# Will this change to a Trainium2 kernel pass its check?

The kernel runs 3 model parts in a row (internvit, dcn, santa) on the 8 cores of one Trainium2 chip. It is written with Tile and Bass and kept as a source tree under src/, which a build step joins into one file. The check builds it, runs it in the instruction-level simulator with the race detector on, and compares the outputs with a reference. The source before the change passes.

## The change

~~~diff
--- a/src/common/norm.py
+++ b/src/common/norm.py
@@ -1,10 +1,24 @@
+from src.common.pe import accumulate
 from src.common.types import ACT, ALU, P
+def statistics(k, f, st, x, n, *ready):
+    f.dve.wait(*ready)
+    width = x.shape[1] // n
+    for i in range(n):
+        ins = k.nc.vector.bn_stats(st[:, i, :], x[:, i * width : (i + 1) * width])
+    return f.dve.tick(ins)
+def aggregate(k, f, mv, parts):
+    for out, part in zip(mv, parts, strict=True):
+        ins = k.nc.vector.bn_aggr(out, part)
+    return f.dve.tick(ins)
+def inverse_root(k, f, rs, var, eps, ready, scale=1.0):
+    nc = k.nc
+    f.act.wait(ready)
+    m = f.act.tick(nc.scalar.activation(rs, var, ACT.Ln, bias=eps[:], scale=scale))
+    f.act.wait(m)
+    return f.act.tick(nc.scalar.activation(rs, rs, ACT.Exp, scale=-0.5))
 def column_sums(k, f, out, x, ready):
     f.pe.wait(ready)
-    n = x.shape[1]
-    for j in range(n):
-        ins = k.nc.tensor.matmul(out, k.c.ones[:], x[:, j, :], start=j == 0, stop=j == n - 1)
-    return f.pe.tick(ins)
+    return f.pe.tick(accumulate(k, out, ((k.c.ones[:], x[:, j, :]) for j in range(x.shape[1]))))
 def center(k, f, c, x, sums, width, sq, helper, *ready):
     nc, n = k.nc, x.shape[1]
     f.dve.wait(*ready)
@@ -14,10 +28,4 @@
     if helper is f.act:
         return cm, f.act.tick(nc.scalar.activation(sq[:], c[:], ACT.Square))
     return cm, helper.tick(nc.gpsimd.tensor_tensor(sq[:], c[:], c[:], ALU.mult))
-def inverse_root(k, f, rs, sums, width, eps, ready):
-    nc = k.nc
-    f.act.wait(ready)
-    m = f.act.tick(nc.scalar.activation(rs[:], sums, ACT.Ln, bias=eps[:], scale=1.0 / width))
-    f.act.wait(m)
-    return f.act.tick(nc.scalar.activation(rs[:], rs[:], ACT.Exp, scale=-0.5))
 
--- a/src/common/pe.py
+++ b/src/common/pe.py
@@ -1,4 +1,16 @@
 from src.common.types import P
+def accumulate(k, out, terms, **flags):
+    terms = list(terms)
+    for i, (lhs, rhs) in enumerate(terms):
+        ins = k.nc.tensor.matmul(out, lhs, rhs, start=i == 0, stop=i == len(terms) - 1, **flags)
+    return ins
+def turn(k, out, src, exact=False):
+    ident = k.c.identf if exact else k.c.ident
+    for o, s in zip(out, src, strict=True):
+        ins = k.nc.tensor.transpose(o, s, ident[:])
+    return ins
+def blocks(ap, n, size=P):
+    return [ap[:, i * size : (i + 1) * size] for i in range(n)]
 def warm(k, bank, n):
     for _ in range(n):
         ins = k.nc.tensor.matmul(bank[:, 0:P], k.c.ones[:], k.c.ones[:], start=True, stop=True)
--- a/src/dcn/cross0.py
+++ b/src/dcn/cross0.py
@@ -1,11 +1,11 @@
 import concourse.bass as bass
 from src.dcn import config as cfg
 from src.dcn import weights
+from src.common.pe import accumulate
 from src.common.types import ACT, ALU, BF16, P
 def product(k, f, bank, w, rhs, n):
     for m in range(2):
-        for j in range(n):
-            ins = k.nc.tensor.matmul(bank[:, m, :], w[:, j, m * P : (m + 1) * P], rhs(j), start=j == 0, stop=j == n - 1)
+        ins = accumulate(k, bank[:, m, :], ((w[:, j, m * P : (m + 1) * P], rhs(j)) for j in range(n)))
     return f.pe.tick(ins)
 def four(ap):
     return ap.rearrange("p (r q) -> p r q", r=4)
@@ -44,8 +44,7 @@
             bank = pp[g // 2][:, g % 2, :].rearrange("p (m q) -> p m q", m=2)
             for m in range(2):
                 c = (2 * g + m) * P
-                for j in range(2):
-                    ins = nc.tensor.matmul(bank[:, m, :], w[:, j, c : c + P], self.h1[:, j, :], start=j == 0, stop=j == 1)
+                ins = accumulate(k, bank[:, m, :], ((w[:, j, c : c + P], self.h1[:, j, :]) for j in range(2)))
             self.shared = f.pe.tick(ins)
             lane, copy = ((f.dve, nc.vector.tensor_copy), (f.act, nc.scalar.copy))[g % 2]
             lane.wait(self.shared)
--- a/src/dcn/cross1.py
+++ b/src/dcn/cross1.py
@@ -1,6 +1,7 @@
 from src.dcn import config as cfg
 from src.dcn.cross0 import four, product
-from src.common.pe import warm
+from src.common.norm import statistics
+from src.common.pe import accumulate, blocks, turn, warm
 from src.common.types import ACT, ALU, LOG_EXP, P
 def run(k, d):
     nc, pp = k.nc, k.arena.pp
@@ -18,26 +19,18 @@
             f.dve.wait(t)
             read = read or t
             xm = f.dve.tick(nc.vector.tensor_add(x2[:], x2[:], x1[:]))
-            z2, turn = pp[1][:, i, 0:256], pp[0][:, i, :].rearrange("p (b c) -> p b c", b=2)
-            for r in range(8):
-                ins = nc.tensor.matmul(z2, k.c.ident[:], d2got[:, r, :], start=r == 0, stop=r == 7)
-            s = f.pe.tick(ins)
+            z2, turned = pp[1][:, i, 0:256], pp[0][:, i, :]
+            s = f.pe.tick(accumulate(k, z2, ((k.c.ident[:], d2got[:, r, :]) for r in range(8))))
             f.finish(s, d2got)
             f.act.wait(s)
             hm = f.act.tick(nc.scalar.activation(h2[:], z2, ACT.Relu, bias=k.tail.col(cfg.N + "b_d2", 0)))
             f.finish(hm, h2)
             f.pe.wait(xm)
-            for b in range(2):
-                for m in range(2):
-                    ins = nc.tensor.transpose(turn[:, b, m * P : (m + 1) * P], x2[:, m, b * P : (b + 1) * P], k.c.identf[:])
-            tm = f.pe.tick(ins)
-            f.dve.wait(tm)
-            for b in range(2):
-                ins = nc.vector.bn_stats(st[:, b, :], turn[:, b, :])
-            sm = f.dve.tick(ins)
+            tm = f.pe.tick(turn(k, blocks(turned, 4), [x2[:, m, b * P : (b + 1) * P] for b in range(2) for m in range(2)], exact=True))
+            sm = statistics(k, f, st, turned, 2, tm)
             f.finish(sm, st)
             f.act.wait(tm, sm)
-            pm = f.act.tick(nc.scalar.copy(xp[:], turn))
+            pm = f.act.tick(nc.scalar.copy(xp[:].rearrange("p b c -> p (b c)"), turned))
             f.finish(pm, xp, x1, x2)
         f.pe.wait(read)
         f.finish(f.pe.tick(warm(k, pp[2][:, 0, :], 40)), pp[2], k.c.ones)
--- a/src/dcn/finish.py
+++ b/src/dcn/finish.py
@@ -1,18 +1,14 @@
 from src.dcn import config as cfg
 from src.dcn.rows import turn_half_a
 from src.internvit.feed import down
-from src.common.types import ACT, ALU, BF16, P
+from src.common.norm import aggregate, inverse_root
+from src.common.pe import accumulate, blocks, turn
+from src.common.types import ALU, BF16, P
 def normalize(k, f, d, h):
     nc = k.nc
     xp, stall, mv, rs = (getattr(d, n + h) for n in ("xp", "stall", "mv", "rs"))
-    for b in range(2):
-        ins = nc.vector.bn_aggr(mv[:, b, :], stall[:, :, b, :])
-    m = f.dve.tick(ins)
-    f.act.wait(m)
-    m = f.act.tick(nc.scalar.activation(rs[:], mv[:, :, 1], ACT.Ln, bias=k.c.eps5[:]))
-    f.act.wait(m)
-    m = f.act.tick(nc.scalar.activation(rs[:], rs[:], ACT.Exp, scale=-0.5))
-    f.dve.wait(m)
+    m = aggregate(k, f, [mv[:, b, :] for b in range(2)], [stall[:, :, b, :] for b in range(2)])
+    f.dve.wait(inverse_root(k, f, rs[:], mv[:, :, 1], k.c.eps5, m))
     for b in range(2):
         ins = nc.vector.tensor_scalar(xp[:, b, :], xp[:, b, :], mv[:, b, 0:1], rs[:, b : b + 1], ALU.subtract, ALU.mult)
     f.dve.wait(f.dve.tick(ins))
@@ -22,9 +18,7 @@
 def token_block(k, f, d, b, bank, out):
     nc = k.nc
     f.pe.wait(out)
-    for m in range(2):
-        ins = nc.tensor.transpose(bank[:, m, :], d.y1[:, b, m * P : (m + 1) * P], k.c.ident[:])
-    t = f.pe.tick(ins)
+    t = f.pe.tick(turn(k, [bank[:, m, :] for m in range(2)], blocks(d.y1[:, b, :], 2)))
     f.dve.wait(out)
     sm = f.dve.tick(nc.vector.bn_stats(d.st3[:, b, :], d.y1[:, b, :]))
     f.act.wait(t)
@@ -39,23 +33,21 @@
             h2all, xp = getattr(d, "h2all" + h), getattr(d, "xp" + h)
             bank = pp[0][:, i, 0:256]
             f.pe.wait(out.get(b - 2))
-            for j in range(8):
-                ins = nc.tensor.matmul(bank, h2all[:, j, i * P : (i + 1) * P], w3[:, j, :], start=j == 0, stop=j == 7)
-            z = f.pe.tick(ins)
+            z = f.pe.tick(accumulate(k, bank, ((h2all[:, j, i * P : (i + 1) * P], w3[:, j, :]) for j in range(8))))
             f.dve.wait(z, ready)
             out[b] = f.dve.tick(nc.vector.tensor_add(d.y1[:, b, :], bank, xp[:, i, :]))
             return z
-        turn = [pp[2][:, 0, 256 * i : 256 * i + 128].bitcast(BF16).rearrange("p (m q) -> p m q", m=2) for i in range(2)]
-        turn.append(pp[2][:, 1, 0:128].bitcast(BF16).rearrange("p (m q) -> p m q", m=2))
+        spare = [pp[2][:, 0, 256 * i : 256 * i + 128].bitcast(BF16).rearrange("p (m q) -> p m q", m=2) for i in range(2)]
+        spare.append(pp[2][:, 1, 0:128].bitcast(BF16).rearrange("p (m q) -> p m q", m=2))
         ready = normalize(k, f, d, "A")
         k.stream.issue(f, "sd0", deep(0, ready))
         deep(1, ready)
-        token_block(k, f, d, 0, turn[0], out[0])
-        _, y = token_block(k, f, d, 1, turn[2], out[1])
+        token_block(k, f, d, 0, spare[0], out[0])
+        _, y = token_block(k, f, d, 1, spare[2], out[1])
         ready = normalize(k, f, d, "B")
         deep(2, ready)
         f.pe.wait(y)
-        sm, ym = token_block(k, f, d, 2, turn[1], out[2])
+        sm, ym = token_block(k, f, d, 2, spare[1], out[2])
         f.finish(sm, d.st3)
         f.finish(ym, d.y1T, pp[2])
         z = deep(3, ready)
--- a/src/internvit/feed.py
+++ b/src/internvit/feed.py
@@ -1,4 +1,5 @@
 from src.internvit import config as cfg
+from src.common.pe import accumulate
 from src.common.types import ACT, P
 class Up:
     def __init__(self, k, f, m, half):
@@ -6,12 +7,11 @@
         self.h = getattr(m, "h" + half)
         self.banks = [k.arena.pp[g // 2][:, g % 2, :].rearrange("p (m q) -> p m q", m=4) for g in range(4)]
     def part(self, g):
-        k, f, nc = self.k, self.f, self.k.nc
+        k, f = self.k, self.f
         w = [k.stream.view(f"up{g // 2 * 2 + i}") for i in range(2)]
         for i in range(4):
             c = (g % 2 * 4 + i) * P
-            for j in range(cfg.KB):
-                ins = nc.tensor.matmul(self.banks[g][:, i, :], w[j // 4][:, j % 4, c : c + P], self.h[:, :, j, :], start=j == 0, stop=j == cfg.KB - 1)
+            ins = accumulate(k, self.banks[g][:, i, :], ((w[j // 4][:, j % 4, c : c + P], self.h[:, :, j, :]) for j in range(cfg.KB)))
         self.done[g] = f.pe.tick(ins)
     def gelu(self, g):
         f, nc = self.f, self.k.nc
--- a/src/internvit/half_b.py
+++ b/src/internvit/half_b.py
@@ -1,13 +1,11 @@
 from src.internvit import config as cfg
 from src.internvit.norm2 import Half
-from src.common.pe import warm
+from src.common.pe import blocks, turn, warm
 from src.common.types import BF16, P, wide
 def prepare(k, f, v, m, psum):
     nc = k.nc
     col = lambda n: k.late.block(cfg.N + n, 8)
-    for j in range(cfg.KB):
-        ins = nc.tensor.transpose(psum[:, j, :], v.xo[:, j * P : (j + 1) * P], k.c.ident[:])
-    t = f.pe.tick(ins)
+    t = f.pe.tick(turn(k, [psum[:, j, :] for j in range(cfg.KB)], blocks(v.xo[:], cfg.KB)))
     nc.vector.tensor_mul(m.db[:], col("b_down"), col("ls_m"))
     d = f.dve.tick(nc.vector.tensor_mul(m.ob[:], col("b_o"), col("ls_a")))
     f.dve.wait(t, d)
--- a/src/internvit/ln1.py
+++ b/src/internvit/ln1.py
@@ -1,6 +1,8 @@
 import concourse.bass as bass
 from src.internvit import config as cfg
-from src.common.types import ACT, ALU, LOG_EXP, P
+from src.common.norm import aggregate, inverse_root
+from src.common.norm import statistics as statistics_of
+from src.common.types import ALU, LOG_EXP, P
 DVE_COPIES = (3, 6)
 EARLY = 2
 def statistics(k, v):
@@ -17,15 +19,9 @@
         for b in range(EARLY):
             f.finish(v.loaded[b], v.xs)
         f.finish(k.late.load(f, f.act, k.sems.late), v.pk1)
-        f.dve.wait(xl)
-        for i in range(2):
-            m = f.dve.tick(nc.vector.bn_stats(v.st6[:, i, :], v.xl[:, 512 * i : 512 * i + 512]))
-        f.dve.wait(m)
-        m = f.dve.tick(nc.vector.bn_aggr(v.mr[:], v.st6[:]))
-        f.act.wait(m)
-        m = f.act.tick(nc.scalar.activation(v.mr[:, 1:2], v.mr[:, 1:2], ACT.Ln, bias=c.eps6[:]))
-        f.act.wait(m)
-        m = f.act.tick(nc.scalar.activation(v.mr[:, 1:2], v.mr[:, 1:2], ACT.Exp, scale=-0.5))
+        f.dve.wait(statistics_of(k, f, v.st6, v.xl, 2, xl))
+        m = aggregate(k, f, [v.mr[:]], [v.st6[:]])
+        m = inverse_root(k, f, v.mr[:, 1:2], v.mr[:, 1:2], c.eps6, m)
         f.finish(m, v.mr, v.xl, v.st6, c.eps6)
         fixed_parts(k, f, v)
 def fixed_parts(k, f, v):
--- a/src/internvit/norm2.py
+++ b/src/internvit/norm2.py
@@ -1,5 +1,6 @@
 from src.internvit import config as cfg
 from src.common.norm import center, column_sums, inverse_root
+from src.common.pe import accumulate
 from src.common.types import P, wide
 class Half:
     def __init__(self, k, f, v, m, name, stats, helper):
@@ -11,11 +12,10 @@
     def wide(self, name):
         return wide(self.k.late.block(cfg.N + name, cfg.KB), cfg.OWN)
     def project(self, bank, blocks=range(cfg.KB)):
-        f, nc, k = self.f, self.k.nc, self.k
+        f, k = self.f, self.k
         w = [k.stream.view("wo0"), k.stream.view("wo1")]
         for m in blocks:
-            for j in range(cfg.KB):
-                ins = nc.tensor.matmul(bank[:, m, :], w[j // 4][:, j % 4, m * P : (m + 1) * P], self.got[:, j, :], start=j == 0, stop=j == cfg.KB - 1)
+            ins = accumulate(k, bank[:, m, :], ((w[j // 4][:, j % 4, m * P : (m + 1) * P], self.got[:, j, :]) for j in range(cfg.KB)))
         self.projected, self.bank = f.pe.tick(ins), bank
         return self.projected
     def residual(self):
@@ -36,7 +36,7 @@
         self.cg = f.dve.tick(nc.vector.tensor_mul(self.c[:], self.c[:], self.wide("g_m")))
     def variance(self):
         self.varied = column_sums(self.k, self.f, self.stats[:, 64:128], self.sq, self.sqm)
-        self.rsm = inverse_root(self.k, self.f, self.rs, self.stats[:, 64:128], cfg.D, self.k.c.eps6, self.varied)
+        self.rsm = inverse_root(self.k, self.f, self.rs[:], self.stats[:, 64:128], self.k.c.eps6, self.varied, 1.0 / cfg.D)
     def finish(self):
         f, nc = self.f, self.k.nc
         f.dve.wait(self.rsm, self.cg)
--- a/src/internvit/qkv.py
+++ b/src/internvit/qkv.py
@@ -1,4 +1,5 @@
 from src.internvit import config as cfg
+from src.common.pe import accumulate
 from src.common.types import ACT, ALU, P
 class Project:
     def __init__(self, k, f, v):
@@ -30,9 +31,7 @@
         f, v, nc = self.f, self.v, self.k.nc
         s = slice(half * cfg.HALF, (half + 1) * cfg.HALF)
         f.pe.wait(*self.scaled, *xt)
-        for j in range(cfg.KB):
-            ins = nc.tensor.matmul(bank, v.ws[:, i, j, :], v.xnT[:, j, s], start=j == 0, stop=j == cfg.KB - 1)
-        return f.pe.tick(ins)
+        return f.pe.tick(accumulate(self.k, bank, ((v.ws[:, i, j, :], v.xnT[:, j, s]) for j in range(cfg.KB))))
     def spread(self, i, half, bank, m):
         f, v, nc = self.f, self.v, self.k.nc
         s = slice(half * cfg.HALF, (half + 1) * cfg.HALF)
@@ -48,8 +47,7 @@
         f.pe.wait(*self.scaled, *xt)
         for b in (2 * part, 2 * part + 1):
             p = half * 4 + b
-            for j in range(cfg.KB):
-                ins = nc.tensor.matmul(bank[:, b, :], v.xnT[:, j, p * P : (p + 1) * P], v.ws[:, 2, j, :], start=j == 0, stop=j == cfg.KB - 1)
+            ins = accumulate(self.k, bank[:, b, :], ((v.xnT[:, j, p * P : (p + 1) * P], v.ws[:, 2, j, :]) for j in range(cfg.KB)))
         m = f.pe.tick(ins)
         if part:
             f.dve.wait(m, self.const)
--- a/src/santa/down.py
+++ b/src/santa/down.py
@@ -1,4 +1,4 @@
-from src.common.pe import warm
+from src.common.pe import accumulate, warm
 from src.common.types import P
 def down(k, f, s, banks, between):
     nc, free = k.nc, {}
@@ -9,9 +9,7 @@
         if n == 8:
             between()
         f.pe.wait(free.get(n - 4))
-        for j in range(8):
-            ins = nc.tensor.matmul(bank, w[j // 2][:, j % 2, m * P : (m + 1) * P], s.hid[:, j, :], start=j == 0, stop=j == 7)
-        z = f.pe.tick(ins)
+        z = f.pe.tick(accumulate(k, bank, ((w[j // 2][:, j % 2, m * P : (m + 1) * P], s.hid[:, j, :]) for j in range(8))))
         part = (s.part0, s.part1)[i]
         lane, copy = ((f.dve, nc.vector.tensor_copy), (f.act, nc.scalar.copy))[n % 2]
         lane.wait(z)
@@ -26,9 +24,8 @@
             f.finish(f.pe.tick(warm(k, pp[2][:, 0, :], 24)), pp[2], k.c.ones)
         for b, (n, y2) in enumerate(((128, s.y2a), (64, s.y2b))):
             t, o = slice(b * P, b * P + n), pp[i][:n, b, 0:P]
-            for r in range(8):
-                nc.tensor.matmul(o, got[:, r, t], k.c.ident[:], start=r == 0, stop=False)
-            z = f.pe.tick(nc.tensor.matmul(o, d.y1T[:, i, t], k.c.ident[:], start=False, stop=True))
+            shares = [got[:, r, t] for r in range(8)] + [d.y1T[:, i, t]]
+            z = f.pe.tick(accumulate(k, o, ((x, k.c.ident[:]) for x in shares)))
             f.dve.wait(z)
             m = f.dve.tick(nc.vector.tensor_add(y2[:n, i, :], o, s.bd[:n, i * P : (i + 1) * P]))
             f.finish(m, y2)
--- a/src/santa/up.py
+++ b/src/santa/up.py
@@ -1,14 +1,10 @@
 from src.santa import config as cfg
+from src.common.norm import aggregate, inverse_root
 from src.common.types import ACT, ALU, GELU, P
 def spread(k, f, s, bank):
     nc, c = k.nc, k.c
-    for b in range(3):
-        ins = nc.vector.bn_aggr(s.mv[:, b, :], s.st3all[:, :, b, :])
-    m = f.dve.tick(ins)
-    f.act.wait(m)
-    r = f.act.tick(nc.scalar.activation(s.rs[:], s.mv[:, :, 1], ACT.Ln, bias=c.eps5[:]))
-    f.act.wait(r)
-    r = f.act.tick(nc.scalar.activation(s.rs[:], s.rs[:], ACT.Exp, scale=-0.5))
+    m = aggregate(k, f, [s.mv[:, b, :] for b in range(3)], [s.st3all[:, :, b, :] for b in range(3)])
+    r = inverse_root(k, f, s.rs[:], s.mv[:, :, 1], c.eps5, m)
     nc.scalar.preload_act_table_set(GELU)
     f.pe.wait(m, r)
     for i in range(2):
~~~

## Review

The diff gives src/common/norm.py a function statistics while src/internvit/ln1.py keeps its own statistics and imports the other under an alias, and the tree is joined into one file. Which files import or define statistics, turn, blocks, aggregate, accumulate or inverse_root already, and which imports elsewhere use an alias?

~~~text
$ grep -rnE '\b(statistics|turn|blocks|aggregate|accumulate|inverse_root)\b|import .* as ' src
src/internvit/norm2.py:1:from src.internvit import config as cfg
src/internvit/norm2.py:2:from src.common.norm import center, column_sums, inverse_root
src/internvit/norm2.py:13:    def project(self, bank, blocks=range(cfg.KB)):
src/internvit/norm2.py:16:        for m in blocks:
src/internvit/norm2.py:39:        self.rsm = inverse_root(self.k, self.f, self.rs, self.stats[:, 64:128], cfg.D, self.k.c.eps6, self.varied)
src/internvit/feed.py:1:from src.internvit import config as cfg
src/internvit/feed.py:22:def down(k, f, m, pair, hid, blocks=range(16)):
src/internvit/feed.py:25:    for j in blocks:
src/internvit/mlp.py:1:from src.internvit import config as cfg
src/internvit/half_b.py:1:from src.internvit import config as cfg
src/internvit/half_b.py:32:        f.finish(att.exps[att.blocks - 1], pp[2])
src/internvit/enter.py:15:        col = k.early.turn(f, None, pp[1][:, 0, :].bitcast(BF16))
src/internvit/enter.py:23:                norm.turn(b - 1)
src/internvit/enter.py:33:        turned = k.late.turn(f, norm.out[7], pp[3][:, 1, :].bitcast(BF16))
src/internvit/enter.py:52:        last = att.read[att.blocks - 1]
src/internvit/enter.py:54:        f.finish(att.exps[att.blocks - 1], pp[2])
src/internvit/attend.py:1:from src.internvit import config as cfg
src/internvit/attend.py:11:        self.blocks, self.read = 0, {}
src/internvit/attend.py:42:        n = self.blocks
src/internvit/attend.py:48:        self.blocks += 1
src/internvit/attend.py:52:        n = self.blocks - 1 - (self.last - kb)
src/internvit/attend.py:87:        self.summed[s] = self.read[self.blocks - 1]
src/internvit/qkv.py:1:from src.internvit import config as cfg
src/internvit/qkv.py:9:        for lane, blocks in ((f.pool, range(0, 4)), (f.dve, range(4, 8))):
src/internvit/qkv.py:11:            for j in blocks:
src/internvit/ln1.py:1:import concourse.bass as bass
src/internvit/ln1.py:2:from src.internvit import config as cfg
src/internvit/ln1.py:6:def statistics(k, v):
src/internvit/ln1.py:59:    def turn(self, b):
src/schedule.py:5:from src.dcn import config as dcn
src/schedule.py:7:from src.dcn import plan as dplan
src/schedule.py:8:from src.internvit import config as vit
src/schedule.py:10:from src.internvit import mlp as vmlp
src/schedule.py:11:from src.internvit import plan as vplan
src/schedule.py:13:from src.santa import config as santa
src/schedule.py:14:from src.santa import mlp as smlp
src/schedule.py:15:from src.santa import plan as splan
src/schedule.py:57:        ln1.statistics(k, v)
src/dcn/cross0.py:1:import concourse.bass as bass
src/dcn/cross0.py:2:from src.dcn import config as cfg
(58 lines in all)
~~~

The list shows src/schedule.py line 57 calling ln1.statistics and shows aliased imports of modules; its first 40 of 58 lines show no function imported under an alias. src/build.py joins these modules. How does it rename two functions of one name, and how does it resolve an aliased function and a local or parameter named turn or blocks?

~~~text
$ cat -n src/build.py | sed -n '1,80p'
1	"""Joins the modules under src/ into the graded kernel file: python src/build.py [output file].
2	
3	The modules import each other as usual, by full path: "from src.common.arena import place", "from src.common import arena".
4	The walk starts at src/main.py. In the joined file each module's top-level names get the module's path as a prefix, so two
5	modules may use the same name. Not supported: "import *", imports of src modules inside a function, look-ups of a
6	module's names by string (globals(), getattr on a module), assignments to another module's names.
7	"""
8	import ast
9	import json
10	import sys
11	from pathlib import Path
12	
13	SRC = Path(__file__).resolve().parent
14	NAME = (SRC / "NAME").read_text().strip()
15	FUNCS = (ast.FunctionDef, ast.AsyncFunctionDef, ast.Lambda)
16	COMPS = (ast.ListComp, ast.SetComp, ast.DictComp, ast.GeneratorExp)
17	
18	
19	def path_of(module):
20	    return SRC.parent / (module.replace(".", "/") + ".py")
21	
22	
23	def bound(nodes):
24	    """Names that these statements bind in their own scope."""
25	    out, todo = set(), list(nodes)
26	    while todo:
27	        n = todo.pop()
28	        if isinstance(n, (ast.FunctionDef, ast.AsyncFunctionDef, ast.ClassDef)):
29	            out.add(n.name)
30	        elif isinstance(n, (ast.Import, ast.ImportFrom)):
31	            out |= {(a.asname or a.name).split(".")[0] for a in n.names}
32	        elif isinstance(n, COMPS):
33	            todo += [x for x in ast.walk(n) if isinstance(x, ast.NamedExpr)]
34	        elif not isinstance(n, ast.Lambda):
35	            if isinstance(n, ast.Name) and not isinstance(n.ctx, ast.Load):
36	                out.add(n.id)
37	            if isinstance(n, (ast.ExceptHandler, ast.MatchAs, ast.MatchStar)) and n.name:
38	                out.add(n.name)
39	            todo += ast.iter_child_nodes(n)
40	    return out
41	
42	
43	class Module:
44	    def __init__(self, name):
45	        self.name, self.text = name, path_of(name).read_text()
46	        self.tree = ast.parse(self.text, str(path_of(name)))
47	        self.prefix = "" if name == "src.main" else name.removeprefix("src.").replace(".", "_") + "__"
48	        self.names, self.modules, self.drop, self.edits, self.strong, self.futures = {}, {}, [], [], set(), []
49	        for n in ast.walk(self.tree):
50	            ours = isinstance(n, ast.ImportFrom) and (n.level or (n.module or "").split(".")[0] == "src")
51	            ours = ours or isinstance(n, ast.Import) and any(a.name.split(".")[0] == "src" for a in n.names)
52	            if ours and (n not in self.tree.body or getattr(n, "level", 0)):
53	                sys.exit(f"{path_of(name)}:{n.lineno}: import src modules at the top of the file, by full path")
54	            if ours:
55	                self.drop.append(n)
56	                for a in n.names:
57	                    if isinstance(n, ast.Import):
58	                        if not a.asname:
59	                            sys.exit(f"{path_of(name)}:{n.lineno}: write 'import {a.name} as x'")
60	                        self.modules[a.asname] = a.name
61	                    elif path_of(f"{n.module}.{a.name}").exists():
62	                        self.modules[a.asname or a.name] = f"{n.module}.{a.name}"
63	                    else:
64	                        self.names[a.asname or a.name] = (n.module, a.name, n.lineno)
65	            elif isinstance(n, ast.ImportFrom) and n.module == "__future__":
66	                self.drop.append(n)
67	        self.own = bound(n for n in self.tree.body if n not in self.drop)
68	        self.imports = list(dict.fromkeys([m for m, _, _ in self.names.values()] + list(self.modules.values())))
69	
70	    def resolve(self, name, at):
71	        if name in self.own:
72	            return self.name, self.prefix + name
73	        if name not in self.names:
74	            sys.exit(f"{at}: {self.name} has no name {name}")
75	        module, there, line = self.names[name]
76	        return load(module).resolve(there, f"{path_of(self.name)}:{line}")
77	
78	    def edit(self, line, col, old, new):
79	        if new != old:
80	            self.edits.append((line, col, old, new))
~~~

src/build.py lines 47 and 56-76 answer the naming question: each module but src.main has a prefix of its own, and an alias resolves to its origin, so the two functions named statistics stay apart; local scopes are not yet seen. In the diff, statistics and inverse_root use wait and tick, aggregate uses tick, and the code that calls them uses finish. Which file defines those, and on which lines?

~~~text
$ grep -rnE 'def (wait|tick|finish|lane|turn|view|warm)\b|class (Flow|Lane)|_maybe_|SCOPE|scope' src
src/internvit/norm2.py:40:    def finish(self):
src/internvit/ln1.py:59:    def turn(self, b):
src/common/params.py:15:    def turn(self, f, loaded, psum):
src/common/flow.py:4:class Lane:
src/common/flow.py:7:    def tick(self, ins):
src/common/flow.py:11:    def wait(self, *marks):
src/common/flow.py:16:class Flow:
src/common/flow.py:25:    def finish(self, mark, *tensors):
src/common/flow.py:31:class Flows:
src/common/stream.py:13:    def view(self, key, part=0):
src/common/pe.py:2:def warm(k, bank, n):
src/build.py:24:    """Names that these statements bind in their own scope."""
src/build.py:82:    def visit(self, n, scopes, top):
src/build.py:83:        """scopes: the local names of the enclosing functions; top: whether n runs when the module is loaded."""
src/build.py:84:        local = lambda name: any(name in s for s in scopes)
src/build.py:99:            if not scopes and self.prefix:
src/build.py:119:                self.visit(x, scopes, top)
src/build.py:123:            inner = [s for s in scopes if not isinstance(s, frozenset)] + [mine]
src/build.py:128:                self.visit(x, scopes, top)
src/build.py:130:                self.visit(x, [*scopes, frozenset(bound(n.body))], top)
src/build.py:132:            self.visit(n.generators[0].iter, scopes, top)
src/build.py:134:            inner = [s for s in scopes if not isinstance(s, frozenset)] + [mine]
src/build.py:143:                self.visit(x, scopes, top)
~~~

src/build.py lines 23-40 and 70-76 left open how a parameter or a local variable that shares a name with an import is treated. What do the lines after 80 do with scopes, class bodies and generator expressions?

~~~text
$ cat -n src/build.py | sed -n '80,150p'
80	            self.edits.append((line, col, old, new))
81	
82	    def visit(self, n, scopes, top):
83	        """scopes: the local names of the enclosing functions; top: whether n runs when the module is loaded."""
84	        local = lambda name: any(name in s for s in scopes)
85	        at = f"{path_of(self.name)}:{getattr(n, 'lineno', 0)}"
86	        if isinstance(n, ast.Attribute) and isinstance(n.value, ast.Name) and n.value.id in self.modules and not local(n.value.id):
87	            assert isinstance(n.ctx, ast.Load) and n.lineno == n.end_lineno, f"{at}: not supported"
88	            home, new = load(self.modules[n.value.id]).resolve(n.attr, at)
89	            self.edits.append((n.lineno, n.col_offset, n.end_col_offset, new))
90	            top and self.strong.add(home)
91	            return
92	        if isinstance(n, ast.Name):
93	            if not local(n.id) and (n.id in self.own or n.id in self.names):
94	                home, new = self.resolve(n.id, at)
95	                self.edit(n.lineno, n.col_offset, n.id, new)
96	                top and self.strong.add(home)
97	            return
98	        if isinstance(n, (ast.Import, ast.ImportFrom)):
99	            if not scopes and self.prefix:
100	                for a in n.names:
101	                    short = (a.asname or a.name).split(".")[0]
102	                    if a.asname or "." not in a.name:
103	                        self.edits.append((a.lineno, a.col_offset, a.end_col_offset, f"{a.name} as {self.prefix}{short}"))
104	                    else:
105	                        self.edits.append((a.lineno, a.col_offset, a.end_col_offset, f"{a.name}, {short} as {self.prefix}{short}"))
106	            return
107	        if isinstance(n, ast.Global):
108	            self.edits.append((n.lineno, n.col_offset, n.end_col_offset, "global " + ", ".join(self.prefix + x for x in n.names)))
109	            return
110	        if isinstance(n, (ast.FunctionDef, ast.AsyncFunctionDef, ast.ClassDef)) and not local(n.name) and n.name in self.own:
111	            line = self.text.split("\n")[n.lineno - 1].encode()
112	            self.edit(n.lineno, line.index(n.name.encode(), line.index(b"class " if isinstance(n, ast.ClassDef) else b"def ", n.col_offset) + 4), n.name, self.prefix + n.name)
113	        if isinstance(n, FUNCS):
114	            a = n.args
115	            args = [*a.posonlyargs, *a.args, *a.kwonlyargs, *filter(None, (a.vararg, a.kwarg))]
116	            outer = [*a.defaults, *filter(None, a.kw_defaults), *getattr(n, "decorator_list", ())]
117	            outer += [x for x in (*(y.annotation for y in args), getattr(n, "returns", None)) if x]
118	            for x in outer:
119	                self.visit(x, scopes, top)
120	            body = n.body if isinstance(n.body, list) else [n.body]
121	            mine = bound(body) | {x.arg for x in args}
122	            mine -= {g for x in ast.walk(n) if isinstance(x, ast.Global) for g in x.names}
123	            inner = [s for s in scopes if not isinstance(s, frozenset)] + [mine]
124	            for x in body:
125	                self.visit(x, inner, False)
126	        elif isinstance(n, ast.ClassDef):
127	            for x in (*n.bases, *n.keywords, *n.decorator_list):
128	                self.visit(x, scopes, top)
129	            for x in n.body:
130	                self.visit(x, [*scopes, frozenset(bound(n.body))], top)
131	        elif isinstance(n, COMPS):
132	            self.visit(n.generators[0].iter, scopes, top)
133	            mine = {x.id for g in n.generators for x in ast.walk(g.target) if isinstance(x, ast.Name)}
134	            inner = [s for s in scopes if not isinstance(s, frozenset)] + [mine]
135	            for x in ast.iter_child_nodes(n):
136	                if x is n.generators[0]:
137	                    for y in (x.target, *x.ifs):
138	                        self.visit(y, inner, top)
139	                else:
140	                    self.visit(x, inner, top)
141	        else:
142	            for x in ast.iter_child_nodes(n):
143	                self.visit(x, scopes, top)
144	
145	    def joined(self):
146	        lines = [x.encode() for x in self.text.rstrip("\n").split("\n")]
147	        for line, col, old, new in sorted(set(self.edits), reverse=True):
148	            end = old if isinstance(old, int) else col + len(old.encode())
149	            lines[line - 1] = lines[line - 1][:col] + new.encode() + lines[line - 1][end:]
150	        for n in self.drop:
~~~

src/build.py lines 92-97, 113-125 and 131-140 answer the scope question: parameters, local variables and generator targets shadow imports as in Python. src/common/flow.py line 4 was named as the home of Lane, lines 7 and 11 of tick and wait. Does a wait attach to one instruction, and can a tick cover earlier instructions that have none?

~~~text
$ cat -n src/common/flow.py | sed -n '1,60p'
1	from contextlib import contextmanager
2	ENGINES = ("pe", "act", "dve", "pool", "sp")
3	SETS = 3
4	class Lane:
5	    def __init__(self, eng, sem, section):
6	        self.eng, self.sem, self.section, self.n, self.seen = eng, sem, section, 0, {}
7	    def tick(self, ins):
8	        ins.then_inc(self.sem, 1)
9	        self.n += 1
10	        return (self.sem, self.n, self.section)
11	    def wait(self, *marks):
12	        for mark in marks:
13	            if mark is not None and mark[2] == self.section and self.seen.get(id(mark[0]), 0) < mark[1]:
14	                self.seen[id(mark[0])] = mark[1]
15	                self.eng.wait_ge(mark[0], mark[1])
16	class Flow:
17	    def __init__(self, done, lanes, section):
18	        self.done, self.lanes, self.section, self.loads = done, lanes, section, {}
19	        for name, lane in lanes.items():
20	            setattr(self, name, lane)
21	    def load(self, lane, sem, out, in_):
22	        lane.eng.dma_start(out=out, in_=in_).then_inc(sem, 16)
23	        self.loads[sem] = self.loads.get(sem, 0) + 16
24	        return (sem, self.loads[sem], self.section)
25	    def finish(self, mark, *tensors):
26	        self.done.setdefault(mark[:2], []).extend(t[:] for t in tensors)
27	    def end(self, *tensors, lanes=ENGINES):
28	        for name in lanes:
29	            if self.lanes[name].n:
30	                self.finish((self.lanes[name].sem, self.lanes[name].n), *tensors)
31	class Flows:
32	    def __init__(self, tc):
33	        nc = tc.nc
34	        self.tc, self.count = tc, 0
35	        self.engines = dict(pe=nc.tensor, act=nc.scalar, dve=nc.vector, pool=nc.gpsimd, sp=nc.sync)
36	        self.sems = [{e: tc.alloc_semaphore(f"{e}{i}") for e in ENGINES} for i in range(SETS)]
37	    @contextmanager
38	    def section(self, name):
39	        sems = self.sems[self.count % SETS]
40	        self.count += 1
41	        done = {}
42	        flow = Flow(done, {e: Lane(self.engines[e], sems[e], self.count) for e in ENGINES}, self.count)
43	        with self.tc.tile_critical(name=name, done=done):
44	            yield flow
45	            for lane in flow.lanes.values():
46	                if lane.n:
47	                    done.setdefault((lane.sem, lane.n), [])
48	            for sem, n in flow.loads.items():
49	                done.setdefault((sem, n), [])
~~~

The grep placed ln1.statistics at src/internvit/ln1.py line 6; the diff drops the mark of the first bn_stats there and hands v.xl and v.st6 to helpers. What are their shapes, which waits stand ahead, and are m, ACT or other dropped names still used later?

~~~text
$ cat -n src/internvit/ln1.py | sed -n '1,62p'
1	import concourse.bass as bass
2	from src.internvit import config as cfg
3	from src.common.types import ACT, ALU, LOG_EXP, P
4	DVE_COPIES = (3, 6)
5	EARLY = 2
6	def statistics(k, v):
7	    nc, ins, c = k.nc, k.ins, k.c
8	    with k.flows.section("vit_statistics") as f:
9	        xl = f.load(f.sp, k.sems.own[0], v.xl[:], ins[cfg.N + "x"][bass.ds(k.spid * P, P), :])
10	        nc.scalar.preload_act_table_set(LOG_EXP)
11	        k.early.load(f, f.act, k.sems.early)
12	        e = f.load(f.act, k.sems.early, v.vrow[0:1, :], ins[cfg.N + "b_v"].rearrange("(o c) -> o c", o=1))
13	        f.finish(e, v.pk0, v.vrow)
14	        for b, n in enumerate("qkv"):
15	            f.finish(f.load(f.sp, k.sems.w[b], v.wraw[:, b], ins[cfg.N + "w_" + n].rearrange("(k p) c -> p k c", p=P)), v.wraw)
16	        v.loaded = [x_load(k, f, v, b) for b in range(EARLY)]
17	        for b in range(EARLY):
18	            f.finish(v.loaded[b], v.xs)
19	        f.finish(k.late.load(f, f.act, k.sems.late), v.pk1)
20	        f.dve.wait(xl)
21	        for i in range(2):
22	            m = f.dve.tick(nc.vector.bn_stats(v.st6[:, i, :], v.xl[:, 512 * i : 512 * i + 512]))
23	        f.dve.wait(m)
24	        m = f.dve.tick(nc.vector.bn_aggr(v.mr[:], v.st6[:]))
25	        f.act.wait(m)
26	        m = f.act.tick(nc.scalar.activation(v.mr[:, 1:2], v.mr[:, 1:2], ACT.Ln, bias=c.eps6[:]))
27	        f.act.wait(m)
28	        m = f.act.tick(nc.scalar.activation(v.mr[:, 1:2], v.mr[:, 1:2], ACT.Exp, scale=-0.5))
29	        f.finish(m, v.mr, v.xl, v.st6, c.eps6)
30	        fixed_parts(k, f, v)
31	def fixed_parts(k, f, v):
32	    nc = k.nc
33	    nc.gpsimd.memset(v.va[:, 0, :, 64:128], 1.0)
34	    f.finish(f.pool.tick(nc.gpsimd.memset(v.va[:, 1, :, 0:64], 1.0)), v.va)
35	    nc.vector.memset(v.mneg[:], 0.0)
36	    f.finish(f.dve.tick(nc.vector.memset(v.qa[64:128, :, :], 0.0)), v.qa, v.mneg)
37	    p = f.dve.tick(nc.vector.memset(v.ka[64:128, :, :], 0.0))
38	    f.dve.wait(p)
39	    f.finish(f.dve.tick(nc.vector.memset(v.ka[64:65, :, :], 1.0)), v.ka)
40	def x_load(k, f, v, b):
41	    return f.load(f.sp, k.sems.x[b], v.xs[:, b, :], k.ins[cfg.N + "x"][b * P : (b + 1) * P, :])
42	def xs_loads(k, f, v):
43	    f.dve.tick(k.nc.vector.tensor_copy(v.mrs[:], v.mrall[:]))
44	    there = (f.dve.sem, f.dve.n, f.dve.section)
45	    f.sp.wait(there)
46	    v.loaded += [x_load(k, f, v, b) for b in range(EARLY, 8)]
47	    f.dve.wait(there)
48	    for i in range(2):
49	        own = f.load(f.sp, k.sems.own[1], v.xo[64 * i : 64 * i + 64, :], k.ins[cfg.N + "x"][bass.ds(k.spid * cfg.OWN + cfg.HALF * i, cfg.OWN), :])
50	    f.finish(own, v.xo)
51	class Norm1:
52	    def __init__(self, k, f, v, banks):
53	        self.k, self.f, self.v, self.banks = k, f, v, banks
54	        self.scaled, self.turned, self.out = {}, {}, {}
55	    def scale(self, b):
56	        f, v, nc = self.f, self.v, self.k.nc
57	        f.dve.wait(v.loaded[b], self.turned.get(b - 3))
58	        self.scaled[b] = f.dve.tick(nc.vector.tensor_scalar(v.xn[:, b % 3, :], v.xs[:, b, :], v.mrs[:, b, 0:1], v.mrs[:, b, 1:2], ALU.subtract, ALU.mult))
59	    def turn(self, b):
60	        f, v, nc, k = self.f, self.v, self.k.nc, self.k
61	        n = len(self.banks)
62	        bank = self.banks[b % n]
~~~

The diff replaces local loops over b, m and r in src/dcn/cross1.py and flattens the PSUM view behind bn_stats and the copy to xp. Which tiles are used there with which shapes, are b, m or r read afterwards, and which waits guard turned, st and xp?

~~~text
$ cat -n src/dcn/cross1.py | sed -n '1,55p'
1	from src.dcn import config as cfg
2	from src.dcn.cross0 import four, product
3	from src.common.pe import warm
4	from src.common.types import ACT, ALU, LOG_EXP, P
5	def run(k, d):
6	    nc, pp = k.nc, k.arena.pp
7	    with k.flows.section("dcn_cross1") as f:
8	        nc.scalar.preload_act_table_set(LOG_EXP)
9	        read = None
10	        for i, h in enumerate("AB"):
11	            x1, x2, xp, st, h2, x1all, d2got = (getattr(d, n + h) for n in ("x1", "x2", "xp", "st", "h2", "x1all", "d2got"))
12	            z1 = pp[2][:, i, :].rearrange("p (m q) -> p m q", m=2)
13	            z = product(k, f, z1, k.stream.view("c1"), lambda j: x1all[:, j // 2, j % 2, :], 16)
14	            f.finish(z, x1all)
15	            f.dve.wait(z)
16	            for m in range(2):
17	                t = f.dve.tick(nc.vector.scalar_tensor_tensor(four(x2[:, m, :]), four(z1[:, m, :]), k.tail.col(cfg.N + "b_c1", m), d.own[:, 4 * i : 4 * i + 4, m, :], ALU.add, ALU.mult))
18	            f.dve.wait(t)
19	            read = read or t
20	            xm = f.dve.tick(nc.vector.tensor_add(x2[:], x2[:], x1[:]))
21	            z2, turn = pp[1][:, i, 0:256], pp[0][:, i, :].rearrange("p (b c) -> p b c", b=2)
22	            for r in range(8):
23	                ins = nc.tensor.matmul(z2, k.c.ident[:], d2got[:, r, :], start=r == 0, stop=r == 7)
24	            s = f.pe.tick(ins)
25	            f.finish(s, d2got)
26	            f.act.wait(s)
27	            hm = f.act.tick(nc.scalar.activation(h2[:], z2, ACT.Relu, bias=k.tail.col(cfg.N + "b_d2", 0)))
28	            f.finish(hm, h2)
29	            f.pe.wait(xm)
30	            for b in range(2):
31	                for m in range(2):
32	                    ins = nc.tensor.transpose(turn[:, b, m * P : (m + 1) * P], x2[:, m, b * P : (b + 1) * P], k.c.identf[:])
33	            tm = f.pe.tick(ins)
34	            f.dve.wait(tm)
35	            for b in range(2):
36	                ins = nc.vector.bn_stats(st[:, b, :], turn[:, b, :])
37	            sm = f.dve.tick(ins)
38	            f.finish(sm, st)
39	            f.act.wait(tm, sm)
40	            pm = f.act.tick(nc.scalar.copy(xp[:], turn))
41	            f.finish(pm, xp, x1, x2)
42	        f.pe.wait(read)
43	        f.finish(f.pe.tick(warm(k, pp[2][:, 0, :], 40)), pp[2], k.c.ones)
44	        f.finish(pm, pp[0], d.own, d.cols2)
45	        f.finish(hm, pp[1])
46	        f.finish(xm, pp[2])
47	        f.finish(tm, k.c.identf, k.c.ident)
48	        f.finish(z, k.stream.slot("c1"))
~~~

src/common/flow.py lines 7-15 show wait_ge as a call of its own on the engine and a tick on one named instruction, so a tick on the second bn_stats in ln1.py says nothing there of the first. src/internvit/ln1.py lines 20-29 and cross1.py lines 30-48 show no later read of the dropped variables. Hazards: an unmigrated caller of inverse_root or product, dropped ACT imports, bn_stats order. Which lines of src use these?

~~~text
$ grep -rnE 'inverse_root\(|column_sums\(|product\(|ACT\.|\bxl\b.*st6|\bst6\b.*[=,] *\(|"st6|"xp|xp[AB]?=|st6=|xl=' src
src/internvit/norm2.py:31:        self.summed = column_sums(self.k, self.f, self.stats[:, 0:64], self.xh, self.xhm)
src/internvit/norm2.py:38:        self.varied = column_sums(self.k, self.f, self.stats[:, 64:128], self.sq, self.sqm)
src/internvit/norm2.py:39:        self.rsm = inverse_root(self.k, self.f, self.rs, self.stats[:, 64:128], cfg.D, self.k.c.eps6, self.varied)
src/internvit/feed.py:20:            ins = nc.scalar.activation(self.m.hid[:, 4 * g + i, :], self.banks[g][:, i, :], ACT.Gelu_apprx_tanh, bias=self.k.late.col(cfg.N + "b_up", 4 * g + i))
src/internvit/plan.py:30:    "st6": ([2, 6], F32, 76000),
src/internvit/attend.py:47:        self.exps[n] = f.act.tick(nc.scalar.activation(v.pT[:, n % RING, :], bank, ACT.Exp))
src/internvit/attend.py:62:            self.log = f.act.tick(nc.scalar.activation(rc, self.mixbanks[s % 2][z, :], ACT.Ln))
src/internvit/attend.py:65:            self.inverse = f.act.tick(nc.scalar.activation(rc, rc, ACT.Exp, scale=-1.0))
src/internvit/qkv.py:42:        a = f.act.tick(nc.scalar.activation(dst[0:64, 0, s], bank[0:64, :], ACT.Identity, bias=b0, scale=scale))
src/internvit/ln1.py:26:        m = f.act.tick(nc.scalar.activation(v.mr[:, 1:2], v.mr[:, 1:2], ACT.Ln, bias=c.eps6[:]))
src/internvit/ln1.py:28:        m = f.act.tick(nc.scalar.activation(v.mr[:, 1:2], v.mr[:, 1:2], ACT.Exp, scale=-0.5))
src/internvit/ln1.py:29:        f.finish(m, v.mr, v.xl, v.st6, c.eps6)
src/dcn/cross0.py:5:def product(k, f, bank, w, rhs, n):
src/dcn/cross0.py:22:        m = product(k, f, self.z[0], k.stream.view("c0"), self.rhs, 8)
src/dcn/cross0.py:33:        m = product(k, f, self.z[1], k.stream.view("d1"), self.rhs, 8)
src/dcn/cross0.py:36:            ins = nc.scalar.activation(self.h1[:, j, :], self.z[1][:, j, :], ACT.Relu, bias=k.tail.col(cfg.N + "b_d1", j))
src/dcn/plan.py:43:    "xpA": ([2, 256], F32, 4096),
src/dcn/plan.py:44:    "xpB": ([2, 256], F32, 6144),
src/dcn/finish.py:7:    xp, stall, mv, rs = (getattr(d, n + h) for n in ("xp", "stall", "mv", "rs"))
src/dcn/finish.py:12:    m = f.act.tick(nc.scalar.activation(rs[:], mv[:, :, 1], ACT.Ln, bias=k.c.eps5[:]))
src/dcn/finish.py:14:    m = f.act.tick(nc.scalar.activation(rs[:], rs[:], ACT.Exp, scale=-0.5))
src/dcn/finish.py:39:            h2all, xp = getattr(d, "h2all" + h), getattr(d, "xp" + h)
src/dcn/finish.py:62:        f.finish(out[3], d.y1, pp[0], d.gn, d.bb, k.c.eps5, *(getattr(d, n + h) for n in ("xp", "stall", "mv", "rs") for h in "AB"))
src/dcn/cross1.py:11:            x1, x2, xp, st, h2, x1all, d2got = (getattr(d, n + h) for n in ("x1", "x2", "xp", "st", "h2", "x1all", "d2got"))
src/dcn/cross1.py:13:            z = product(k, f, z1, k.stream.view("c1"), lambda j: x1all[:, j // 2, j % 2, :], 16)
src/dcn/cross1.py:27:            hm = f.act.tick(nc.scalar.activation(h2[:], z2, ACT.Relu, bias=k.tail.col(cfg.N + "b_d2", 0)))
src/common/norm.py:2:def column_sums(k, f, out, x, ready):
src/common/norm.py:15:        return cm, f.act.tick(nc.scalar.activation(sq[:], c[:], ACT.Square))
src/common/norm.py:17:def inverse_root(k, f, rs, sums, width, eps, ready):
src/common/norm.py:20:    m = f.act.tick(nc.scalar.activation(rs[:], sums, ACT.Ln, bias=eps[:], scale=1.0 / width))
src/common/norm.py:22:    return f.act.tick(nc.scalar.activation(rs[:], rs[:], ACT.Exp, scale=-0.5))
src/santa/up.py:9:    r = f.act.tick(nc.scalar.activation(s.rs[:], s.mv[:, :, 1], ACT.Ln, bias=c.eps5[:]))
src/santa/up.py:11:    r = f.act.tick(nc.scalar.activation(s.rs[:], s.rs[:], ACT.Exp, scale=-0.5))
src/santa/up.py:30:        self.h[j] = f.act.tick(nc.scalar.activation(s.h[:, j, :], t, ACT.Identity, bias=k.tail.col(cfg.N + "b_m", j), scale=k.tail.col(cfg.N + "g_m", j)))
src/santa/up.py:51:            out.append(f.act.tick(nc.scalar.activation(s.hid[:, m, :], banks[bank][:, m % 2, 0:192], ACT.Gelu_apprx_tanh, bias=k.tail.col(cfg.N + "b_up", m))))
~~~

src/common/flow.py lines 7-9 leave open whether the increment of a later DVE instruction also vouches for an earlier one without a tick, which the replacement of src/internvit/ln1.py lines 21-24 relies on between bn_stats and bn_aggr. Where do the pages on the chip, Tile and Bass state completion order within one engine and what the race detector accepts?

~~~text
$ grep -rnE 'in[- ]order|program order|same engine|race detect|retire|pipelin|then_inc' docs
(library or docs, not printed)
~~~

The src grep shows one caller of inverse_root, norm2.py line 39, and ACT uses in ln1.py and finish.py only on replaced lines; xp is [2, 256] and st6 [2, 6] in the plans. For DVE order the docs grep pointed to docs/trainium-docs/engines/02-vector-engine.md lines 313-354. Do those lines say when an earlier bn_stats without increment is visible?

~~~text
$ cat -n docs/trainium-docs/engines/02-vector-engine.md | sed -n '311,362p'
(library or docs, not printed)
~~~

docs/trainium-docs/engines/02-vector-engine.md line 325 answers in part: in trn2 measurements with relaxed ordering (the default) and no semaphore between two adjacent DVE ops, it reports stale data in two DVE cases: a [P,1] result of tensor_reduce that the following op takes as its per-partition scalar, and a tensor_copy that reads the end of a tile which the op ahead of it had just filled (about the last 32 bf16 columns); a semaphore, one DVE op in between or forced strict ordering each cured these. Whether the second bn_stats's increment covers the first stays open. Does the library source state how the race detector orders instructions that complete on one engine?

~~~text
$ grep -rnE 'complet\w* in (program |issue )?order|(finish|retire)\w* in (program |issue )?order|in-order (complet|engine|retire)|(later|last) instruction.{0,60}(covers|implies|earlier)|increments?.{0,60}earlier instruction|happens[-_ ]before|same[- ]engine.{0,80}(order|race|wait)' lib/concourse
(library or docs, not printed)
~~~

src/dcn/cross0.py lines 22 and 33 call product with self.rhs, whose body is still unseen, and accumulate now evaluates every rhs before the first matmul. The diff also divides x.shape[1] of v.xl and of a pp bank by n. What does rhs do, and which shapes and memory do xl, st6, mr, pp and stA have?

~~~text
$ grep -rnE 'rhs|"(xl|st6|mr|stA|stB|xo|y1)":|pp *=|pp\[.*=.*tile|\.pp\b.*=|F32, *\(?psum|def (place|tile)|KB *=|\bD *=|bn_stats|p \(b c\)|p \([a-z] [a-z]\)"' src
src/main.py:21:def tile_stack_internvit_dcn_santa_kernel(tc, ins, outs):
src/internvit/config.py:3:KB = D // 128
src/internvit/feed.py:7:        self.banks = [k.arena.pp[g // 2][:, g % 2, :].rearrange("p (m q) -> p m q", m=4) for g in range(4)]
src/internvit/mlp.py:7:    nc, pp = k.nc, k.arena.pp
src/internvit/mlp.py:37:    pp = k.arena.pp
src/internvit/half_b.py:19:    pp = k.arena.pp
src/internvit/plan.py:6:    "xl": ([1024], BF16, 16384),
src/internvit/plan.py:18:    "xo": ([1024], BF16, 67584),
src/internvit/plan.py:30:    "st6": ([2, 6], F32, 76000),
src/internvit/plan.py:31:    "mr": ([2], F32, 76064),
src/internvit/enter.py:8:    pp = k.arena.pp
src/internvit/enter.py:14:        vbank = [pp[2][:, i, :].rearrange("p (b c) -> p b c", b=4) for i in range(2)]
src/internvit/ln1.py:22:            m = f.dve.tick(nc.vector.bn_stats(v.st6[:, i, :], v.xl[:, 512 * i : 512 * i + 512]))
src/dcn/rows.py:3:    nc, pp = k.nc, k.arena.pp
src/dcn/cross0.py:5:def product(k, f, bank, w, rhs, n):
src/dcn/cross0.py:8:            ins = k.nc.tensor.matmul(bank[:, m, :], w[:, j, m * P : (m + 1) * P], rhs(j), start=j == 0, stop=j == n - 1)
src/dcn/cross0.py:17:        self.rhs = lambda j: d.yT[:, 4 * self.i : 4 * self.i + 4, j, :]
src/dcn/cross0.py:18:        self.z = [k.arena.pp[2][:, j, :].rearrange("p (m q) -> p m q", m=2) for j in range(2)]
src/dcn/cross0.py:22:        m = product(k, f, self.z[0], k.stream.view("c0"), self.rhs, 8)
src/dcn/cross0.py:33:        m = product(k, f, self.z[1], k.stream.view("d1"), self.rhs, 8)
src/dcn/cross0.py:39:        k, f, nc, pp = self.k, self.f, self.k.nc, self.k.arena.pp
src/dcn/cross0.py:57:    nc, pp = k.nc, k.arena.pp
src/dcn/plan.py:19:    "stA": ([2, 6], F32, 77376),
src/dcn/plan.py:20:    "stB": ([2, 6], F32, 77440),
src/dcn/plan.py:49:    "y1": ([4, 256], BF16, 40960),
src/dcn/finish.py:29:    sm = f.dve.tick(nc.vector.bn_stats(d.st3[:, b, :], d.y1[:, b, :]))
src/dcn/finish.py:33:    nc, pp = k.nc, k.arena.pp
src/dcn/cross1.py:6:    nc, pp = k.nc, k.arena.pp
src/dcn/cross1.py:21:            z2, turn = pp[1][:, i, 0:256], pp[0][:, i, :].rearrange("p (b c) -> p b c", b=2)
src/dcn/cross1.py:36:                ins = nc.vector.bn_stats(st[:, b, :], turn[:, b, :])
src/common/arena.py:22:        self.pp = [nc.alloc_psum_tensor(f"pp{i}", [P, 2, 512], F32) for i in range(4)]
src/common/arena.py:27:    def place(self, layer, places, area=WORK_AT, limit=WORK_BYTES):
src/santa/mlp.py:7:    pp = k.arena.pp
src/santa/mlp.py:21:    pp = k.arena.pp
src/build.py:181:    def place(name):
~~~

The lines answer the rhs and shape question: rhs at cross0.py line 17 is a plain slice without a wait, xl is [1024] BF16 and each pp bank has 512 F32 columns. The point of one engine's completion order stays open and is weighed from fixed_parts and cross1.py. Does the changed kernel pass the check?

## Verdict

1. The change moves repeated matmul, transpose, bn_stats, bn_aggr and Ln/Exp code into helpers. 2. Names: src/build.py lines 47, 56-76 and 92-140 prefix the names of each module but src.main, resolve aliases and respect locals, so norm's statistics and ln1.statistics stay apart, as do blocks parameters. Closed. 3. Callers: the one inverse_root caller, norm2.py line 39, is migrated with scale 1.0/cfg.D; ACT in ln1.py and finish.py stood on replaced lines. Closed. 4. Early evaluation in accumulate: rhs at cross0.py line 17 and the lambda at cross1.py line 13 are slices, with no wait to move. Closed. 5. cross1: blocks b*2+m start at column (b*2+m)*128 = b*256+m*128, the old address; width is 512/2 = 256; xp is [2, 256], so its flattened copy likely has the old layout. Waits tm and sm remain. 6. Weightiest: ln1.py lines 21-24 gave both bn_stats a tick and waited for count 2 before bn_aggr; now the second alone ticks and the wait is for 1. No other DVE tick stands ahead in that section's printed lines, and flow.py lines 7-15 derive later counts from lane.n. Whether the second's increment covers the first was not found in the lines read; this is open. cross1.py lines 35-38 and ln1.py lines 35-36 rely on the same cover in a passing kernel, so it likely holds. Outcome: passes.

Forecast: passes.

## The check

~~~text
tile_stack_internvit_dcn_santa.py: 34 modules, 1403 lines
Relative error of output 0 in the simulator: 2.823e-03
Relative error of output 1 in the simulator: 4.592e-03
Relative error of output 2 in the simulator: 5.191e-03
1 passed
~~~

## What the pass rests on

The changed kernel passed with relative errors up to 5.191e-03, and the one DVE tick in ln1.py for two bn_stats was the point left open. The safety of that hunk rests on the wait around statistics_of in src/internvit/ln1.py. Do the present lines show that wait as the one thing between the writes of st6 and bn_aggr?

~~~text
$ cat -n src/internvit/ln1.py | sed -n '6,34p'
6	DVE_COPIES = (3, 6)
7	EARLY = 2
8	def statistics(k, v):
9	    nc, ins, c = k.nc, k.ins, k.c
10	    with k.flows.section("vit_statistics") as f:
11	        xl = f.load(f.sp, k.sems.own[0], v.xl[:], ins[cfg.N + "x"][bass.ds(k.spid * P, P), :])
12	        nc.scalar.preload_act_table_set(LOG_EXP)
13	        k.early.load(f, f.act, k.sems.early)
14	        e = f.load(f.act, k.sems.early, v.vrow[0:1, :], ins[cfg.N + "b_v"].rearrange("(o c) -> o c", o=1))
15	        f.finish(e, v.pk0, v.vrow)
16	        for b, n in enumerate("qkv"):
17	            f.finish(f.load(f.sp, k.sems.w[b], v.wraw[:, b], ins[cfg.N + "w_" + n].rearrange("(k p) c -> p k c", p=P)), v.wraw)
18	        v.loaded = [x_load(k, f, v, b) for b in range(EARLY)]
19	        for b in range(EARLY):
20	            f.finish(v.loaded[b], v.xs)
21	        f.finish(k.late.load(f, f.act, k.sems.late), v.pk1)
22	        f.dve.wait(statistics_of(k, f, v.st6, v.xl, 2, xl))
23	        m = aggregate(k, f, [v.mr[:]], [v.st6[:]])
24	        m = inverse_root(k, f, v.mr[:, 1:2], v.mr[:, 1:2], c.eps6, m)
25	        f.finish(m, v.mr, v.xl, v.st6, c.eps6)
26	        fixed_parts(k, f, v)
27	def fixed_parts(k, f, v):
28	    nc = k.nc
29	    nc.gpsimd.memset(v.va[:, 0, :, 64:128], 1.0)
30	    f.finish(f.pool.tick(nc.gpsimd.memset(v.va[:, 1, :, 0:64], 1.0)), v.va)
31	    nc.vector.memset(v.mneg[:], 0.0)
32	    f.finish(f.dve.tick(nc.vector.memset(v.qa[64:128, :, :], 0.0)), v.qa, v.mneg)
33	    p = f.dve.tick(nc.vector.memset(v.ka[64:128, :, :], 0.0))
34	    f.dve.wait(p)
~~~

Lines 22 and 23 of src/internvit/ln1.py answer the question: the wait wrapped around statistics_of is the printed wait between both bn_stats writes of st6 and the bn_aggr that reads them on the same engine. Does the kernel still pass when both bn_stats and their mark stay and just this wait is taken away?

In src/internvit/ln1.py line 22, f.dve.wait on the mark of statistics_of holds bn_aggr until the second bn_stats has incremented the DVE semaphore. It orders the writes of v.st6 before the read by bn_aggr on the same engine. Without the wait the counts stay as they are, so no wait should block, and the race detector should report a RaceCondition on st6 between bn_stats and bn_aggr.

~~~diff
--- a/src/internvit/ln1.py
+++ b/src/internvit/ln1.py
@@ -19,7 +19,7 @@
         for b in range(EARLY):
             f.finish(v.loaded[b], v.xs)
         f.finish(k.late.load(f, f.act, k.sems.late), v.pk1)
-        f.dve.wait(statistics_of(k, f, v.st6, v.xl, 2, xl))
+        statistics_of(k, f, v.st6, v.xl, 2, xl)
         m = aggregate(k, f, [v.mr[:]], [v.st6[:]])
         m = inverse_root(k, f, v.mr[:, 1:2], v.mr[:, 1:2], c.eps6, m)
         f.finish(m, v.mr, v.xl, v.st6, c.eps6)
~~~

Likely a data race: a RaceCondition from the race detector on the DVE engine in vit_statistics, where bn_aggr reads st6 while nothing orders it after bn_stats; no deadlock.

~~~text
tile_stack_internvit_dcn_santa.py: 34 modules, 1403 lines
E   concourse.bass_interp.WorkerRaceCondition: Worker process crashed during simulation: 1 (exit code 1), 2 (exit code 1), 3 (exit code 1), 4 (exit code 1), 5 (exit code 1), 6 (exit code 1), 7 (exit code 1), 8 (exit code 1)
E   Worker 1 raised bass_rust.RaceCondition: Single-core race (core 0)
E   READ(timed_kernel/vit_st6_159) without proper synchronization with prior op WRITE(timed_kernel/vit_st6_159) which is DVE instruction #5, but this READ is only synchronized with DVE instructions through #0.
E   Prior Instruction I-277 : DVE BNStats wait:S[own0]>=16 out=[dt.float32@timed_kernel/vit_st6_159_set:[[12, 128], [1, 6]]] in=[dt.bfloat16@timed_kernel/vit_xl_135_set:[[1024, 128], [1, 512]]]  layer=timed_kernel
E   Current Instruction I-279 : DVE BNStatsAggregate out=[dt.float32@timed_kernel/vit_mr_160_set:[[2, 128], [1, 2]]] in=[dt.float32@timed_kernel/vit_st6_159_set:[[12, 128], [1, 12]]]  update:S[dve1]++1 layer=timed_kernel
E   Prior WRITE AP: PhysicalAccessPattern(ap=[[12, 128], [1, 6]], offset=0, dtype=dt.float32, dynamic_ap_info=None, memref='timed_kernel/vit_st6_159', memsetref='timed_kernel/vit_st6_159_set', shape_register=None, bass_ap=None)
E   Current READ AP: PhysicalAccessPattern(ap=[[12, 128], [1, 12]], offset=0, dtype=dt.float32, dynamic_ap_info=None, memref='timed_kernel/vit_st6_159', memsetref='timed_kernel/vit_st6_159_set', shape_register=None, bass_ap=None)
E   Shadow view of prior WRITE:30
E   Shadow view of current READ:33
E   Prior Instruction Traceback:
E     File "test_sim_stack_internvit_dcn_santa.py", line 1161, in test_tile_stack_internvit_dcn_santa
E       _rtest()
E     File "test_sim_stack_internvit_dcn_santa.py", line 867, in test_tile_stack_internvit_dcn_santa
E       _ret = tile_stack_internvit_dcn_santa_kernel(tc, ins, outs)
E     File "src/main.py:23, in tile_stack_internvit_dcn_santa_kernel
E       schedule__run(k)
E     File "src/schedule.py:57, in schedule__run
E       internvit_ln1__statistics(k, v)
E     File "src/internvit/ln1.py:22, in internvit_ln1__statistics
E       common_norm__statistics(k, f, v.st6, v.xl, 2, xl)
E     File "src/common/norm.py:7, in common_norm__statistics
E       ins = k.nc.vector.bn_stats(st[:, i, :], x[:, i * width : (i + 1) * width])
E   Current Instruction Traceback:
E     File "test_sim_stack_internvit_dcn_santa.py", line 1161, in test_tile_stack_internvit_dcn_santa
E       _rtest()
E     File "test_sim_stack_internvit_dcn_santa.py", line 867, in test_tile_stack_internvit_dcn_santa
E       _ret = tile_stack_internvit_dcn_santa_kernel(tc, ins, outs)
E     File "src/main.py:23, in tile_stack_internvit_dcn_santa_kernel
E       schedule__run(k)
E     File "src/schedule.py:57, in schedule__run
E       internvit_ln1__statistics(k, v)
E     File "src/internvit/ln1.py:23, in internvit_ln1__statistics
E       m = common_norm__aggregate(k, f, [v.mr[:]], [v.st6[:]])
E     File "src/common/norm.py:11, in common_norm__aggregate
E       ins = k.nc.vector.bn_aggr(out, part)
E   caused by RuntimeError: in instruction I-279: OpDebugInfo(OpDebugInfoData { op_name: None, tensorizer_id: None, filename: Some("tile_stack_internvit_dcn_santa.py"), lineno: Some(526), bass_funcname: Some("common_norm__aggregate"), kernel_name: Some("test_tile_stack_internvit_dcn_santa:timed_kernel"), 
E   (The other workers' errors are in this exception's `raised`, and on stderr.)
1 failed
~~~

## Why

In src/internvit/ln1.py, both bn_stats write v.st6 and bn_aggr reads it, all on DVE. The change drops the first bn_stats's tick; f.dve.wait still stands on the mark of the second before bn_aggr, and the kernel passed. Taking away just that wait gave a RaceCondition: the READ of vit_st6 by bn_aggr (I-279) against the WRITE by the first bn_stats (I-277), the one without a tick. So in the passing run the wait on the second's mark sufficed for the first's write too. The runs do not isolate the other hunks, such as accumulate, turn or the flattened copy to xp.

In ln1.py, with a wait on the last bn_stats's mark before bn_aggr the kernel passed, with or without a tick on the first; without that wait the changed kernel raced on st6.

Read before the verdict: src/build.py:1-80, src/build.py:80-150, src/common/flow.py:1-60, src/internvit/ln1.py:1-62, src/dcn/cross1.py:1-55, docs/trainium-docs/engines/02-vector-engine.md:311-362.
